# Will this change to a Trainium2 kernel pass its check?

The kernel runs 3 model parts in a row (vith, minicpm2, bitnet) on the 8 cores of one Trainium2 chip. It is written with Tile and Bass and kept as a source tree under src/, which a build step joins into one file. The check builds it, runs it in the instruction-level simulator with the race detector on, and compares the outputs with a reference. The source before the change passes.

## The change

~~~diff
--- a/src/minicpm2/tables.py
+++ b/src/minicpm2/tables.py
@@ -14,19 +14,20 @@
     scale = k.sb["m_scale"]
     g.memset(scale[:], SCALE)
     g.affine_select(out=scale[:, 1:2], in_=scale[:, 1:2], compare_op=ALU.is_ge, fill=1.0, base=-64, pattern=[[0, 1]], channel_multiplier=1)
-def turn(k):
+def turn(k, turn_banks):
     nc, trig = k.nc, k.sb["m_trig"]
     for c in range(2):
         v = k.dve.mark(nc.vector.tensor_copy(trig[:, c, :, 32:64], trig[:, c, :, 0:32]))
         wait(nc.vector, k.dve, v)
         v = k.dve.mark(nc.vector.tensor_copy(trig[:, c, :, 64:128], trig[:, c, :, 0:64]))
         wait(nc.tensor, k.dve, v)
-        ps = k.bank16(c, 128, 512)
+        ps = k.bank16(turn_banks[c], 128, 512)
         for i in range(4):
             tr = nc.tensor.transpose(ps[:, i * 128 : (i + 1) * 128], trig[:, c, i, :], k.sb["ident"][:])
         wait(nc.scalar, k.pe, k.pe.mark(tr))
         k.act.mark(nc.scalar.copy(k.sb[("m_cos", "m_sin")[c]][:], ps))
+        yield
     k.dve.mark(nc.vector.memset(k.sb["m_p"][:], 0.0))
-    k.finish(pe=[0, 1, "m_trig", "ident"], dve=["m_trig", "m_p"], act=[0, 1, "m_cos", "m_sin"])
+    k.finish(pe=[*turn_banks, "m_trig", "ident"], dve=["m_trig", "m_p"], act=[*turn_banks, "m_cos", "m_sin"])
     yield
 
--- a/src/schedule.py
+++ b/src/schedule.py
@@ -26,10 +26,8 @@
     weave(k, "warm_start", warm(k, 3, 1, 8))
 def _vith(k, stream):
     k.stage = "v_qkv"
-    weave(k, "v_qkv0", v_qkv.run(k, V0), (stream.beside(6), 0, 1))
-    weave(k, "v_qkv1", v_qkv.run(k, V1), (stream.beside(5), 0, 1))
-    weave(k, "m_tables", m_tables.turn(k))
-    weave(k, "b_tables", b_tables.build(k))
+    weave(k, "v_qkv0", v_qkv.run(k, V0), (stream.beside(6), 0, 1), (m_tables.turn(k, banks.TURNS), 2, 1))
+    weave(k, "v_qkv1", v_qkv.run(k, V1), (stream.beside(5), 0, 1), (b_tables.build(k), 1, 1))
     k.stage = "v_attn"
     mixed = {}
     weave(k, "v_attn", v_attention.run(k, mixed), (stream.beside(10), 0, 1), (warm(k, banks.SUM, 3, 4), 0, 1), (warm(k, banks.SUM, 7, 1), 3, 1), (by(3, v_oproj.run(k, V0, mixed=mixed)), 7, 1))
~~~

## Review

The diff passes banks.TURNS to m_tables.turn and weaves it with v_qkv0, and weaves b_tables.build with v_qkv1. Where are TURNS, bank16, finish, weave and the table functions defined and used in src/?

~~~text
$ grep -rnE 'TURNS|turn_banks|def bank16|def bank|def finish|def weave|def mark|def wait|m_tables|b_tables|m_trig|m_cos|m_sin|"m_p"' src
src/minicpm2/output.py:10:def finish(k, part, half=None):
src/minicpm2/output.py:14:def turn(k, part, turn_banks, half=None):
src/minicpm2/output.py:17:    yield from rows.turn(k, out, k.sb[f"m_y{part.name}"][:, t, :], turn_banks, 8 if half is None else 3)
src/minicpm2/tables.py:7:        engine.dma_start(k.sb["m_trig"][:, c, :, 0:32], k.ins[name][:, :].rearrange("(i t) c -> t i c", t=128))
src/minicpm2/tables.py:18:    nc, trig = k.nc, k.sb["m_trig"]
src/minicpm2/tables.py:28:        k.act.mark(nc.scalar.copy(k.sb[("m_cos", "m_sin")[c]][:], ps))
src/minicpm2/tables.py:29:    k.dve.mark(nc.vector.memset(k.sb["m_p"][:], 0.0))
src/minicpm2/tables.py:30:    k.finish(pe=[0, 1, "m_trig", "ident"], dve=["m_trig", "m_p"], act=[0, 1, "m_cos", "m_sin"])
src/minicpm2/plan.py:19:    ("m_trig", (128, 2, 4, 128), BF16, "start", "v_qkv"),
src/minicpm2/plan.py:20:    ("m_cos", (128, TOKENS), BF16, "start", "m_c"),
src/minicpm2/plan.py:21:    ("m_sin", (128, TOKENS), BF16, "start", "m_c"),
src/minicpm2/plan.py:30:    ("m_p", (128, 3, TOKENS), BF16, "v_qkv", "b_oproj"),
src/minicpm2/attention.py:41:    yield from attention.run(k, units, sb["m_p"], sb["m_stat"], mixes, by_act=lambda u: u % 2 == 0)
src/minicpm2/attention.py:42:    banks, names = attention.used_banks(units), [f"m_pt{n}", "m_p", "m_stat"]
src/minicpm2/qkv.py:16:    t1 = k.dve.mark(nc.vector.scalar_tensor_tensor(sb["m_t1"][:, i, 0:n], ps, sb["m_scale"][:, i : i + 1], sb["m_cos"][:, part.cols], op0=ALU.mult, op1=ALU.mult))
src/minicpm2/qkv.py:24:    v = k.dve.mark(nc.vector.scalar_tensor_tensor(sb["m_t2"][:, i, 0:n], ps, sb["m_scale"][:, i : i + 1], sb["m_sin"][:, part.cols], op0=ALU.mult, op1=ALU.mult))
src/minicpm2/qkv.py:65:        dve=[0, 1, "m_t1", "m_t2", "m_q01", "m_kq", "m_v", "m_cos", "m_sin", "m_scale"],
src/schedule.py:1:from src.bitnet import cache as b_cache, down as b_down, mix as b_mix, mlp as b_mlp, norms as b_norms, oproj as b_oproj, qkv as b_qkv, rope as b_rope, scores as b_scores, tables as b_tables
src/schedule.py:6:from src.minicpm2 import attention as m_attention, mlp as m_mlp, norms as m_norms, oproj as m_oproj, output as m_output, qkv as m_qkv, tables as m_tables
src/schedule.py:20:    m_tables.load(k, k.nc.sync)
src/schedule.py:21:    b_tables.load(k, k.nc.sync)
src/schedule.py:22:    m_tables.build(k)
src/schedule.py:31:    weave(k, "m_tables", m_tables.turn(k))
src/schedule.py:32:    weave(k, "b_tables", b_tables.build(k))
src/schedule.py:129:        weave(k, f"m_rowsc{first}", m_output.turn(k, C, banks.TURNS, half=first))
src/common/section.py:6:    def mark(self, inst):
src/common/section.py:10:def wait(engine, line, count):
src/common/section.py:33:def weave(k, name, main, *others):
src/common/banks.py:7:TURNS = (6, 7)
src/common/attention.py:6:    return (*banks.SCORES[: len(units)], *banks.TURNS[: len(units)])
src/common/attention.py:40:        ps = k.bank16(banks.TURNS[u % 2], 128, len(unit.starts) * unit.rows)
src/common/attention.py:46:        src = k.bank16(banks.TURNS[u % 2], 128, len(unit.starts) * unit.rows).rearrange("p (c n) -> p c n", n=unit.rows)
src/common/attention.py:53:        pending.append((u % 2, mixes[u](banks.TURNS[u % 2])))
src/common/kernel.py:9:    def bank(self, i, rows, cols, row0=0, col0=0):
src/common/kernel.py:11:    def bank16(self, i, rows, cols, row0=0, col0=0):
src/common/kernel.py:14:    def finish(self, **used):
src/vith/output.py:6:def finish(k, part):
src/vith/output.py:9:def turn(k, part, turn_banks):
src/vith/output.py:10:    yield from rows.turn(k, _rows(k, part), k.sb[f"v_y{part.name}"][:], turn_banks)
src/bitnet/scores.py:48:def run(k, key_banks, row_banks, turn_banks):
(43 lines in all)
~~~

The grep showed TURNS = (6, 7) at src/common/banks.py:7, weave at src/common/section.py:33, and bank16 and finish in src/common/kernel.py. What do mark, wait and weave do with counts, and when are others stepped?

~~~text
$ cat -n src/common/section.py | sed -n '1,60p'
1	from contextlib import contextmanager
2	SETS = 3
3	class Line:
4	    def __init__(self, tc, name):
5	        self.sem, self.count = tc.alloc_semaphore(name), 0
6	    def mark(self, inst):
7	        inst.then_inc(self.sem, 1)
8	        self.count += 1
9	        return self.count
10	def wait(engine, line, count):
11	    if count:
12	        engine.wait_ge(line.sem, count)
13	class Lines:
14	    def __init__(self, tc):
15	        self.sets = [{n: Line(tc, f"{n}{i}") for n in ("pe", "act", "dve", "pool")} for i in range(SETS)]
16	        self.turn = 0
17	    def next(self):
18	        self.turn += 1
19	        lines = self.sets[self.turn % SETS]
20	        for line in lines.values():
21	            line.count = 0
22	        return lines
23	@contextmanager
24	def section(k, name):
25	    lines = k.lines.next()
26	    k.pe, k.act, k.dve, k.pool = (lines[n] for n in ("pe", "act", "dve", "pool"))
27	    k.done = {}
28	    with k.tc.tile_critical(name=name, done=k.done):
29	        yield
30	        for line in lines.values():
31	            if line.count:
32	                k.done.setdefault((line.sem, line.count), [])
33	def weave(k, name, main, *others):
34	    with section(k, name):
35	        for i, _ in enumerate(main):
36	            for stage, first, every in others:
37	                if i >= first and (i - first) % every == 0:
38	                    next(stage, None)
39	        for stage, _, _ in others:
40	            for _ in stage:
41	                pass
~~~

The grep showed that TURNS is (6, 7) at src/common/banks.py:7, so turn would move from banks 0 and 1 to banks 6 and 7. Which other names in that file cover banks 6 and 7?

~~~text
$ cat -n src/common/banks.py | sed -n '1,30p'
1	PRODUCTS = (0, 1)
2	WIDE = (0, 1, 3, 4)
3	HIGH = (3, 4, 5, 6)
4	SUM = 2
5	LN_STAT = 7
6	SCORES = (3, 4, 5)
7	TURNS = (6, 7)
8	B_QKV, B_OPROJ = 0, 7
9	B_ROPE = (0, 1)
10	B_KEYS, B_ROWS, B_BACK = (2, 3), (4, 5), (6, 7)
11	B_MIX = (7, 5)
12	B_GATE, B_UP, B_HID = 4, 5, 6
13	B_DOWN = 7
~~~

The first grep pointed to bank16 at line 11 and finish at line 14 of src/common/kernel.py. What memory does bank16 address, and which order does finish declare for the names it is given?

~~~text
$ cat -n src/common/kernel.py | sed -n '1,60p'
1	from src.common.hw import BF16
2	from src.common.section import Lines
3	class Kernel:
4	    def __init__(self, tc, ins, outs, arena):
5	        self.tc, self.nc, self.ins, self.outs = tc, tc.nc, ins, outs
6	        self.sb, self.banks = arena, arena.banks
7	        self.lines = Lines(tc)
8	        self.dram = {}
9	    def bank(self, i, rows, cols, row0=0, col0=0):
10	        return self.banks[i][row0 : row0 + rows, col0 : col0 + cols]
11	    def bank16(self, i, rows, cols, row0=0, col0=0):
12	        view = self.banks[i][row0 : row0 + rows, :].bitcast(BF16)
13	        return view[:, col0 : col0 + cols]
14	    def finish(self, **used):
15	        for name, things in used.items():
16	            line = getattr(self, name)
17	            assert line.count, name
18	            listed = self.done.setdefault((line.sem, line.count), [])
19	            listed.extend((self.banks[t] if isinstance(t, int) else self.sb[t])[:] for t in things)
20	    def named(self, *aps):
21	        return [self.sb.name_of[ap.tensor.name] for ap in aps]
~~~

The grep placed the weaves of m_tables.turn and b_tables.build at src/schedule.py:31-32. What runs before and after them, and which stream is beside v_qkv?

~~~text
$ cat -n src/schedule.py | sed -n '1,60p'
1	from src.bitnet import cache as b_cache, down as b_down, mix as b_mix, mlp as b_mlp, norms as b_norms, oproj as b_oproj, qkv as b_qkv, rope as b_rope, scores as b_scores, tables as b_tables
2	from src.common import banks, consts, vectors
3	from src.common.matmul import by, warm
4	from src.common.parts import A, B, C, V0, V1
5	from src.common.section import weave
6	from src.minicpm2 import attention as m_attention, mlp as m_mlp, norms as m_norms, oproj as m_oproj, output as m_output, qkv as m_qkv, tables as m_tables
7	from src.vith import attention as v_attention, embed, mlp as v_mlp, norms as v_norms, oproj as v_oproj, output as v_output, qkv as v_qkv
8	STAGES = ["start", "v_qkv", "v_attn", "v_mlp", "m_ab", "m_c", "b_attn", "b_oproj", "b_mlp", "tail", "end"]
9	def _start(k, stream):
10	    embed.load(k)
11	    embed.load_vectors(k)
12	    weave(k, "vectors_clear", vectors.clear(k))
13	    consts.build(k)
14	    stream.now(3)
15	    vectors.load(k)
16	    weave(k, "embed", embed.turn(k))
17	    for half in (V0, V1):
18	        weave(k, f"v_first{half.name}", v_norms.first(k, half))
19	        v_norms.share(k, half)
20	    m_tables.load(k, k.nc.sync)
21	    b_tables.load(k, k.nc.sync)
22	    m_tables.build(k)
23	    weave(k, "vectors", vectors.turn(k, 3))
24	    for half in (V0, V1):
25	        weave(k, f"v_bias{half.name}", v_norms.add_bias(k, half, "vith_b_o"))
26	    weave(k, "warm_start", warm(k, 3, 1, 8))
27	def _vith(k, stream):
28	    k.stage = "v_qkv"
29	    weave(k, "v_qkv0", v_qkv.run(k, V0), (stream.beside(6), 0, 1))
30	    weave(k, "v_qkv1", v_qkv.run(k, V1), (stream.beside(5), 0, 1))
31	    weave(k, "m_tables", m_tables.turn(k))
32	    weave(k, "b_tables", b_tables.build(k))
33	    k.stage = "v_attn"
34	    mixed = {}
35	    weave(k, "v_attn", v_attention.run(k, mixed), (stream.beside(10), 0, 1), (warm(k, banks.SUM, 3, 4), 0, 1), (warm(k, banks.SUM, 7, 1), 3, 1), (by(3, v_oproj.run(k, V0, mixed=mixed)), 7, 1))
36	    v_oproj.share(k, V0)
37	    weave(k, "v_oproj1", v_oproj.run(k, V1, banks=banks.HIGH))
38	    v_oproj.share(k, V1)
39	    weave(k, "v_norm0", v_norms.second(k, V0))
40	    v_norms.share(k, V0)
41	    keys = [(lo, min(60, lo + 8), (5, 6, 3, 4)[i % 4], i % 2 == 0) for i, lo in enumerate(range(0, 60, 8))]
42	    weave(k, "v_norm1", b_cache.turns(k, keys), (v_norms.second(k, V1), 2, 1), (m_mlp.clear(k), 7, 1))
43	    v_norms.share(k, V1)
44	    k.stage = "v_mlp"
45	    weave(k, "v_up0", v_mlp.up(k, V0), (stream.beside(3), 0, 1))
46	    weave(k, "v_down0", v_mlp.down(k, V0))
47	    v_oproj.share(k, V0)
48	    weave(k, "v_up1", v_mlp.up(k, V1, banks=banks.HIGH[:2]))
49	    weave(k, "v_down1", v_mlp.down(k, V1, every=5), (_v0_to_m(k), 1, 1), (stream.beside(3), 0, 1))
50	    m_norms.share(k, A)
51	    m_norms.share(k, B)
52	    v_oproj.share(k, V1)
53	def _v0_to_m(k):
54	    yield from v_output.finish(k, V0)
55	    for part in (A, B):
56	        yield from m_norms.first(k, part, k.dve.count)
57	def _v1_to_m(k):
58	    yield from v_output.finish(k, V1)
59	    yield from m_norms.first(k, C, k.dve.count)
60	def _minicpm2(k, stream):
~~~

Banks 6 and 7 are TURNS; LN_STAT is 7 and HIGH has 6; the two functions join v_qkv sections, whose shared count k.dve restarts per section. src/schedule.py:7 names v_qkv as src/vith/qkv.py: which banks does it write, and does it wait on counts that interleaved marks would alter?

~~~text
$ cat -n src/vith/qkv.py | sed -n '1,60p'
1	from src.common.banks import PRODUCTS, SUM
2	from src.common.hw import ALU, FN
3	from src.common.matmul import pipeline
4	from src.common.section import wait
5	from src.common.vectors import column
6	from src.vith.config import DIM, HEADS, SCALE, TILES
7	ORDER = [("v_wv", "vith_b_v", "v_vt"), ("v_wq", "vith_b_q", "v_q"), ("v_wk", "vith_b_k", "v_k")]
8	def run(k, part):
9	    nc, sb, vec = k.nc, k.sb, k.sb["vec"]
10	    h = sb[f"v_hall{part.name}"][:].rearrange("p r (t n) -> p r t n", n=part.width)
11	    jobs = [(w, column(b).start + j, out, j) for w, b, out in ORDER for j in range(HEADS)]
12	    groups = [(DIM, part.count, [[(sb[w][:, t, j * DIM : (j + 1) * DIM], h[:, :, t, :]) for t in range(TILES)]]) for w, _, _, j in jobs]
13	    def take(g, ps, v):
14	        _, b, out, j = jobs[g]
15	        dst, bias = sb[out][:, j, part.cols], vec[0:DIM, b : b + 1]
16	        if out == "v_q":
17	            wait(nc.vector, k.pe, v)
18	            return k.dve, k.dve.mark(nc.vector.tensor_scalar(dst, ps, bias, SCALE, op0=ALU.add, op1=ALU.mult))
19	        wait(nc.scalar, k.pe, v)
20	        return k.act, k.act.mark(nc.scalar.activation(dst, ps, FN.Identity, bias=bias))
21	    yield from pipeline(k, groups, PRODUCTS, take)
22	    first = part.first // 128
23	    turned = k.bank16(SUM, 128, 2 * HEADS * DIM)
24	    wait(nc.tensor, k.act, 2)
25	    for c in range(2):
26	        for j in range(HEADS):
27	            at = (c * HEADS + j) * DIM
28	            tr = nc.tensor.transpose(turned[:, at : at + DIM], sb["v_vt"][:, j, part.first + c * 128 : part.first + (c + 1) * 128], sb["ident"][0:DIM, 0:DIM])
29	    v = k.pe.mark(tr)
30	    wait(nc.vector, k.pe, v)
31	    k.dve.mark(nc.vector.tensor_copy(sb["v_v"][:, first : first + 2, :], turned.rearrange("p (c d) -> p c d", c=2)))
32	    k.finish(
33	        pe=[*PRODUCTS, SUM, f"v_hall{part.name}", "v_wq", "v_wk", "v_wv", "v_vt", "ident"],
34	        act=[*PRODUCTS, "v_vt", "v_k", "vec"],
35	        dve=[*PRODUCTS, SUM, "v_q", "v_v", "vec"],
36	    )
37	    yield
~~~

src/vith/qkv.py uses banks 0, 1 and 2, and line 24 waits for a fixed k.act count of 2, which interleaved copies could alter. Line 3 imports pipeline from src/common/matmul.py: when does it yield, and are its counts stored from marks or computed?

~~~text
$ cat -n src/common/matmul.py | sed -n '1,60p'
1	from src.common.section import wait
2	def pipeline(k, groups, banks, take, every=None, lag=0):
3	    assert lag < len(banks)
4	    pe, free, filled, issued = k.nc.tensor, {}, [], 0
5	    def evacuate():
6	        g, ps, count = filled.pop(0)
7	        free[banks[g % len(banks)]] = take(g, ps, count)
8	    for g, (rows, cols, products) in enumerate(groups):
9	        bank = banks[g % len(banks)]
10	        if bank in free:
11	            wait(pe, *free[bank])
12	        ps = k.bank(bank, rows, cols * len(products))
13	        for i, steps in enumerate(products):
14	            for s, (lhsT, rhs) in enumerate(steps):
15	                mm = pe.matmul(ps[:, i * cols : (i + 1) * cols], lhsT=lhsT, rhs=rhs, start=s == 0, stop=s == len(steps) - 1)
16	                issued += 1
17	                if every and issued % every == 0 and (s < len(steps) - 1 or i < len(products) - 1):
18	                    yield
19	        filled.append((g, ps, k.pe.mark(mm)))
20	        if len(filled) > lag:
21	            evacuate()
22	        yield
23	    while filled:
24	        evacuate()
25	def by(steps, stage):
26	    for i, _ in enumerate(stage):
27	        if i % steps == steps - 1:
28	            yield
29	def warm(k, bank, steps, count):
30	    for step in range(steps):
31	        for _ in range(count):
32	            mm = k.nc.tensor.matmul(k.bank(bank, 128, 512), lhsT=k.sb["ident"][:], rhs=k.sb["filler"][:], start=True, stop=True)
33	        k.pe.mark(mm)
34	        if step == steps - 1:
35	            k.finish(pe=[bank, "ident", "filler"])
36	        yield
~~~

pipeline, as src/vith/qkv.py:21 calls it, evacuates each group before it yields and waits on counts that take returns, so those follow interleaving; the fixed 2 in src/vith/qkv.py:24 stays. b_tables is imported from src/bitnet at src/schedule.py:1: which banks, tiles, and fixed or stored counts does build use, and does it yield?

~~~text
$ cat -n src/bitnet/tables.py | sed -n '1,60p'
1	from src.common.hw import ALU
2	from src.common.section import wait
3	def load(k, engine):
4	    for c, name in enumerate(("bitnet_cos", "bitnet_sin")):
5	        for at in (0, 64):
6	            engine.dma_start(k.sb["b_trig"][at : at + 64, c : c + 1], k.ins[name][:, :].rearrange("o e -> e o"))
7	def build(k):
8	    v, sb = k.nc.vector, k.sb
9	    sgn, rot = sb["b_sgn"], sb["b_rot"]
10	    wait(v, k.dve, k.dve.mark(v.tensor_copy(sgn[:], sb["b_trig"][:])))
11	    wait(v, k.dve, k.dve.mark(v.tensor_scalar(sgn[64:128, 1:2], sgn[64:128, 1:2], -1.0, None, op0=ALU.mult)))
12	    wait(v, k.dve, k.dve.mark(v.tensor_scalar(rot[:], sb["swap"][:], sgn[:, 1:2], None, op0=ALU.mult)))
13	    k.dve.mark(v.scalar_tensor_tensor(rot[:], sb["ident"][:], sgn[:, 0:1], rot[:], op0=ALU.mult, op1=ALU.add))
14	    k.finish(dve=["b_sgn", "b_trig", "b_rot", "swap", "ident"])
15	    yield
~~~

b_tables.build issues DVE work alone, waits on its own returned counts, and yields once; it uses no bank. What are the plan's stages of b_sgn, b_rot, b_trig, m_p and m_trig, how large is HEADS, and where are beside and the arena?

~~~text
$ grep -rnE '^(HEADS|DIM|TILES)|, HEADS|"b_(sgn|rot|trig)"|"(start|v_qkv)", "|"v_qkv"\)|def beside|def now|class Stream|class Arena|"swap",|"ident",|"filler",|"v_(q|k|v|vt)",' src
src/minicpm2/config.py:3:TILES = WIDTH // 128
src/minicpm2/config.py:5:HEADS = 3
src/minicpm2/config.py:6:DIM = 64
src/minicpm2/plan.py:4:from src.minicpm2.config import DIM, HEADS, HIDDEN, HID_TILES, PART_TILES, TILES, WIDTH
src/minicpm2/plan.py:11:    ("m_wqkv", (128, TILES, PARTS), BF16, "v_qkv", "m_c"),
src/minicpm2/plan.py:17:    ("m_turn", (128, 128), BF16, "start", "m_c"),
src/minicpm2/plan.py:18:    ("m_scale", (128, 2), F32, "start", "m_c"),
src/minicpm2/plan.py:19:    ("m_trig", (128, 2, 4, 128), BF16, "start", "v_qkv"),
src/minicpm2/plan.py:20:    ("m_cos", (128, TOKENS), BF16, "start", "m_c"),
src/minicpm2/plan.py:21:    ("m_sin", (128, TOKENS), BF16, "start", "m_c"),
src/minicpm2/plan.py:30:    ("m_p", (128, 3, TOKENS), BF16, "v_qkv", "b_oproj"),
src/minicpm2/plan.py:51:        (f"m_pt{_n}", (128, HEADS, max(PART_TILES[_n]) + 1, _p.count), BF16, *_attn),
src/minicpm2/attention.py:3:from src.minicpm2.config import DIM, HEADS, PART_TILES, TILE_SIZES, TILE_STARTS
src/minicpm2/attention.py:44:        pe=[*banks, *names, *(["m_q01"] if set(heads) - {2} else []), *(["m_kq"] if set(heads) - {1} else []), *(["m_k2"] if set(heads) - {0} else []), "m_v", "ident", "causal"],
src/minicpm2/qkv.py:63:        pe=[0, 1, f"m_hall{part.name}", "m_wqkv", "m_turn", "m_raw", "m_kq", "m_vt", "swap", "ident"],
src/schedule.py:8:STAGES = ["start", "v_qkv", "v_attn", "v_mlp", "m_ab", "m_c", "b_attn", "b_oproj", "b_mlp", "tail", "end"]
src/common/norm.py:5:_LIVES = (("v0", "start", "v_mlp"), ("v1", "start", "v_mlp"), ("ma", "v_mlp", "m_ab"), ("mb", "v_mlp", "b_attn"), ("mc", "m_ab", "b_mlp"), ("b", "m_c", "end"))
src/common/arena.py:35:class Arena:
src/common/stream.py:15:class Stream:
src/common/stream.py:35:    def now(self, count):
src/common/stream.py:39:    def beside(self, count, each=1, behind="pe"):
src/common/rows.py:16:        k.finish(pe=["ident", b, *k.named(y)], **{name: [b, *k.named(out)]})
src/common/consts.py:5:    ("ident", (128, 128), BF16, "start", "end"),
src/common/consts.py:6:    ("ident32", (128, 128), F32, "start", "end"),
src/common/consts.py:7:    ("swap", (128, 128), BF16, "start", "end"),
src/common/consts.py:8:    ("ones", (128, 128), BF16, "start", "end"),
src/common/consts.py:9:    ("one32", (128, 1), F32, "start", "end"),
src/common/consts.py:10:    ("filler", (128, 512), BF16, "start", "end"),
src/common/consts.py:11:    ("eps", (128, 1), F32, "start", "end"),
src/common/consts.py:12:    ("causal", (128, 128), BF16, "start", "end"),
src/common/consts.py:23:    for name in ("ident", "ident32"):
src/common/vectors.py:10:ENTRIES = [("vec_rows", (128, 128), BF16, "start", "start"), ("vec", (128, TOTAL), F32, "start", "end")]
src/common/matmul.py:35:            k.finish(pe=[bank, "ident", "filler"])
src/common/residual.py:16:    k.finish(pe=[bank, "ident", *k.named(rs)], dve=[bank, *k.named(x, *([copy16] if copy16 is not None else []))])
src/vith/config.py:3:TILES = WIDTH // 128
src/vith/config.py:4:HEADS = 2
src/vith/config.py:5:DIM = 80
src/vith/plan.py:4:from src.vith.config import DIM, HEADS, HIDDEN, HID_TILES, MINE, TILES, WIDTH
src/vith/plan.py:12:    ("v_wq", (128, TILES, MINE), BF16, "start", "v_qkv"),
src/vith/plan.py:13:    ("v_wk", (128, TILES, MINE), BF16, "start", "v_qkv"),
(85 lines in all)
~~~

HEADS is 2 in src/vith/config.py, so the v part of the ORDER list gives two k.act marks; m_p starts at v_qkv and m_trig ends there; the lines shown leave out the b_sgn and b_rot entries. src/common/stream.py:39 has beside with behind="pe": does it wait on counts of this section, and on which queue?

~~~text
$ cat -n src/common/stream.py | sed -n '1,60p'
1	from src.common.section import section
2	RING = 6
3	class Load:
4	    def __init__(self, name, src, stage, view=lambda t: t[:], cut=1):
5	        self.name, self.src, self.stage, self.view, self.cut = name, src, stage, view, cut
6	    def pieces(self):
7	        return [(self, i) for i in range(self.cut)]
8	    def operands(self, k, i):
9	        dst, src = self.view(k.sb[self.name]), self.src(k)
10	        if self.cut == 1:
11	            return dst, src
12	        n = dst.shape[1]
13	        lo, hi = i * n // self.cut, (i + 1) * n // self.cut
14	        return dst[:, lo:hi], src[:, lo:hi]
15	class Stream:
16	    def __init__(self, k, loads, stages):
17	        self.k, self.stages = k, stages
18	        self.queue = [piece for load in loads for piece in load.pieces()]
19	        self.issued, self.counts = 0, {}
20	        self.ring = [k.tc.alloc_semaphore(f"load{i}") for i in range(RING)]
21	    def _issue(self):
22	        k, (load, i) = self.k, self.queue.pop(0)
23	        assert self.stages.index(load.stage) <= self.stages.index(k.stage), f"{load.name} is not due in {k.stage}"
24	        if self.counts.get("section") is not k.done:
25	            self.counts = {"section": k.done}
26	        slot = self.issued % RING
27	        sem, before = self.ring[slot], self.counts.get(slot, 0)
28	        if before:
29	            k.nc.sync.wait_ge(sem, before)
30	        dst, src = load.operands(k, i)
31	        k.nc.sync.dma_start(dst, src).then_inc(sem, 16)
32	        self.counts[slot] = before + 16
33	        k.done.setdefault((sem, before + 16), []).append(k.sb[load.name][:])
34	        self.issued += 1
35	    def now(self, count):
36	        for _ in range(count):
37	            with section(self.k, f"load_{self.issued}"):
38	                self._issue()
39	    def beside(self, count, each=1, behind="pe"):
40	        k = self.k
41	        line = getattr(k, behind)
42	        while not line.count:
43	            yield
44	        while count > 0:
45	            k.nc.sync.wait_ge(line.sem, line.count)
46	            for _ in range(min(each, count)):
47	                self._issue()
48	            count -= each
49	            yield
~~~

beside waits on sync for PE counts already marked in the same section, and loads only what is due in k.stage. The stage lists of b_sgn, b_rot and b_trig are still unread, and m_p starts at v_qkv: how do src/common/arena.py and the plan decide who may share bytes in v_qkv?

~~~text
$ grep -rnE '"b_(sgn|rot|trig)", \(|\.index\(|tile\(|overlap|alive|lives|< *last|last *<|first *<=|release|_pool\(|bufs=' src
src/common/arena.py:13:        a, b = stages.index(first), stages.index(last)
src/common/stream.py:23:        assert self.stages.index(load.stage) <= self.stages.index(k.stage), f"{load.name} is not due in {k.stage}"
src/vith/embed.py:18:        tr = k.nc.tensor.transpose(ps[:, t * OWN : (t + 1) * OWN], tile(t), k.sb["ident"][0:OWN, 0:OWN])
src/build.py:112:            self.edit(n.lineno, line.index(n.name.encode(), line.index(b"class " if isinstance(n, ast.ClassDef) else b"def ", n.col_offset) + 4), n.name, self.prefix + n.name)
src/bitnet/plan.py:18:    ("b_trig", (128, 2), BF16, "start", "v_qkv"),
src/bitnet/plan.py:19:    ("b_sgn", (128, 2), F32, "start", "v_qkv"),
src/bitnet/plan.py:20:    ("b_rot", (128, 128), BF16, "start", "b_attn"),
~~~

b_trig and b_sgn live from start to v_qkv and b_rot from start to b_attn; src/common/arena.py:13 turns first and last into stage indices. Is the last stage inclusive there, so that m_p, m_trig and the v_qkv tiles cannot share bytes, and how are the banks allocated?

~~~text
$ cat -n src/common/arena.py | sed -n '1,60p'
1	from concourse import mybir
2	from src.common.hw import BF16, F32
3	ALIGN = 64
4	SPARE = 1024
5	def bytes_of(shape, dtype):
6	    n = mybir.dt.size(dtype)
7	    for d in shape[1:]:
8	        n *= d
9	    return -(-n // ALIGN) * ALIGN
10	def lay(entries, stages, base, limit):
11	    spans = {}
12	    for order, (name, shape, dtype, first, last) in enumerate(entries):
13	        a, b = stages.index(first), stages.index(last)
14	        assert a <= b and name not in spans, name
15	        spans[name] = (bytes_of(shape, dtype), a, b, order)
16	    queue = sorted(spans, key=lambda n: (-(spans[n][2] - spans[n][1]) * spans[n][0], spans[n][3]))
17	    for _ in range(50):
18	        placed, out = [], {}
19	        for name in queue:
20	            size, a, b, _ = spans[name]
21	            at = base
22	            for lo, hi in sorted((lo, hi) for lo, hi, c, d in placed if not (d < a or b < c)):
23	                if lo - at >= size:
24	                    break
25	                at = max(at, hi)
26	            if at + size > limit:
27	                break
28	            placed.append((at, at + size, a, b))
29	            out[name] = at
30	        else:
31	            return out, max(hi for _, hi, _, _ in placed)
32	        queue.remove(name)
33	        queue.insert(max(0, len(out) // 2), name)
34	    raise AssertionError(f"{name}: no room for {size} bytes")
35	class Arena:
36	    def __init__(self, nc, entries, stages):
37	        base = -(-nc.sbuf_base // ALIGN) * ALIGN
38	        at, top = lay(entries, stages, base, nc.sbuf_usable_end - SPARE)
39	        self.slab = nc.alloc_sbuf_tensor("arena", [128, (top - nc.sbuf_base) // 2], BF16)
40	        self.sb = {e[0]: nc.alloc_sbuf_tensor_at(e[0], list(e[1]), e[2], offset=at[e[0]]) for e in entries}
41	        self.name_of = {t.name: n for n, t in self.sb.items()}
42	        self.banks = [nc.alloc_psum_tensor(f"bank{i}", [128, 512], F32) for i in range(8)]
43	    def __getitem__(self, name):
44	        return self.sb[name]
~~~

src/common/arena.py:22 compares inclusive stage ends, so tiles that both live in v_qkv get separate bytes, and line 42 allocates eight separate PSUM banks. The library code for sections was not read, so cross-section waits stay open. Does the changed kernel pass when the check runs it?

## Verdict

1. The change moves m_tables.turn into section v_qkv0, from banks 0 and 1 to banks 6 and 7, and b_tables.build into v_qkv1. Before, each had a section of its own.
2. Banks: src/vith/qkv.py uses PRODUCTS (0, 1) and SUM (2); TURNS is (6, 7) at src/common/banks.py:7. No bank is shared, and finish lists turn_banks.
3. The heaviest risk is the fixed wait for k.act 2 at src/vith/qkv.py:24. HEADS is 2 and the v jobs come first, so pipeline steps 0 and 1 mark ACT 1 and 2. weave starts turn at step 2, after that step's group: its copies mark ACT 3 and 4. Count 2 still means both v_vt writes. build marks DVE alone.
4. The other counts waited for in qkv, pipeline, turn and build come from mark's return value, so interleaving shifts them consistently; stream.beside reads line.count (src/common/stream.py:45). With 6 and 5 loads on a ring of 6, stream's own waits in these two sections are for PE marks already issued. Every wait in the section follows its increment in program order, so no cycle appears there.
5. Bytes: m_trig, m_p, b_trig, b_sgn and b_rot live in v_qkv, and src/common/arena.py:22 keeps overlapping stages apart, ends included.
6. finish runs after the last accesses it lists: turn at step 4, build at step 1.
7. Open: the section waits on earlier loads and the reuse of three semaphore sets after two sections vanish. That library code was not read. Reuse still comes every third section (src/common/section.py:19), so it likely holds.

Forecast: passes.

## The check

~~~text
tile_stack_vith_minicpm2_bitnet.py: 50 modules, 1741 lines
Relative error of output 0 in the simulator: 3.357e-03
Relative error of output 1 in the simulator: 3.805e-03
Relative error of output 2 in the simulator: 6.495e-03
1 passed
~~~

## What the pass rests on

The check passed. The fixed k.act wait carries little, as PE already waits before group 3 for the second v_vt evacuation through free at src/common/matmul.py:10-11. The bank choice remains as the stronger guard: what does the check report when turn goes back to banks 0 and 1 while it stays woven into v_qkv0?

Banks 6 and 7 keep the transposes of turn away from PRODUCTS. With banks 0 and 1, the transposes at step 2 fill bank 0 after group 2 was evacuated by DVE, and ACT copies bank 0 to m_cos. For bank 0, group 4 waits through free for the DVE evacuation of group 2, and pipeline does not know of the ACT copy. No wait then orders the group 4 matmul after that copy; group 5 and the m_sin copy in bank 1 stand likewise.

~~~diff
--- a/src/schedule.py
+++ b/src/schedule.py
@@ -26,7 +26,7 @@
     weave(k, "warm_start", warm(k, 3, 1, 8))
 def _vith(k, stream):
     k.stage = "v_qkv"
-    weave(k, "v_qkv0", v_qkv.run(k, V0), (stream.beside(6), 0, 1), (m_tables.turn(k, banks.TURNS), 2, 1))
+    weave(k, "v_qkv0", v_qkv.run(k, V0), (stream.beside(6), 0, 1), (m_tables.turn(k, banks.PRODUCTS), 2, 1))
     weave(k, "v_qkv1", v_qkv.run(k, V1), (stream.beside(5), 0, 1), (b_tables.build(k), 1, 1))
     k.stage = "v_attn"
     mixed = {}
~~~

The build should succeed and the run should likely stop with a PsumBankConflict on bank 0, between the PE matmul of group 4 and the ACT copy to m_cos.

~~~text
tile_stack_vith_minicpm2_bitnet.py: 50 modules, 1741 lines
E   concourse.bass_interp.WorkerRaceCondition: Worker process crashed during simulation: 1 (exit code 1), 2 (exit code 1), 3 (exit code 1), 4 (exit code 1), 5 (exit code 1), 6 (exit code 1), 7 (exit code 1), 8 (exit code 1)
E   Worker 1 raised bass_rust.PsumBankConflict: PSUM bank conflict (core 0): PE WRITE(bank0) and the earlier Activation READ(bank0) both use PSUM bank 0, partitions 0-31, and nothing orders them: the earlier instruction is Activation instruction #13 and engine PE is only synchronized with Activation instructions through #12. Two engines may not access one 2048-byte PSUM bank within the same 32-partition quadrant at the same time, reads included and whether or not their bytes overlap (here partitions 0-127 on Activation and 0-79 on PE): the bank is one single-ported RAM per partition and the hardware does not arbitrate. On trn2 the NEFF runs to completion and NRT reports TRAINIUM_NC_ERROR_TYPE_PSUM_COLLISION (NRT_EXEC_COMPLETED_WITH_ERR, code 1004), a colliding read can return corrupted data and a colliding Activation or DVE write is mostly dropped; measured for every pairing of a PE write, an Activation read or write and a DVE read or write in one block, clean across quadrants and across banks. Order the two with a semaphore wait, or put them on different banks. (neuron-cc's schedule
E   Prior Instruction I-546 : ACT TensorCopy wait:S[pe0]>=6 out=[dt.bfloat16@timed_kernel/m_cos_167_set:[[512, 128], [1, 512]]] in=[dt.bfloat16@bank0_set:[[1024, 128], [1, 512]]]  update:S[act0]++1 layer=timed_kernel
E   Current Instruction I-573 :  PE Matmult wait:S[load2]>=16 out=[dt.float32@bank0_set:[[512, 80], [1, 256]]] in=[dt.bfloat16@timed_kernel/v_hall0_141_set:[[2560, 128], [320, 8], [1, 32]], dt.bfloat16@timed_kernel/v_wk_123_set:[[1600, 128], [1, 80]]] start_tensor_calc=True stop_tensor_calc=False tile_size=(128, 128) tile_position=(0, 0)  layer=timed_kernel
E   Prior READ AP: PhysicalAccessPattern(ap=[[1024, 128], [1, 512]], offset=0, dtype=dt.bfloat16, dynamic_ap_info=None, memref='bank0', memsetref='bank0_set', shape_register=None, bass_ap=None)
E   Current WRITE AP: PhysicalAccessPattern(ap=[[512, 80], [1, 256]], offset=0, dtype=dt.float32, dynamic_ap_info=None, memref='bank0', memsetref='bank0_set', shape_register=None, bass_ap=None)
E   Prior Instruction Traceback:
E     File "test_sim_stack_vith_minicpm2_bitnet.py", line 1161, in test_tile_stack_vith_minicpm2_bitnet
E       _rtest()
E     File "test_sim_stack_vith_minicpm2_bitnet.py", line 867, in test_tile_stack_vith_minicpm2_bitnet
E       _ret = tile_stack_vith_minicpm2_bitnet_kernel(tc, ins, outs)
E     File "src/main.py:20, in tile_stack_vith_minicpm2_bitnet_kernel
E       schedule__run(k, common_stream__Stream(k, vith_plan__LOADS + bitnet_plan__KEYS + minicpm2_plan__LOADS + bitnet_plan__LOADS, schedule__STAGES))
E     File "src/schedule.py:132, in schedule__run
E       schedule___vith(k, stream)
E     File "src/schedule.py:29, in schedule___vith
E       common_section__weave(k, "v_qkv0", vith_qkv__run(k, common_parts__V0), (stream.beside(6), 0, 1), (minicpm2_tables__turn(k, common_banks__PRODUCTS), 2, 1))
E     File "src/common/section.py:38, in common_section__weave
E       next(stage, None)
E     File "src/minicpm2/tables.py:28, in minicpm2_tables__turn
E       k.act.mark(nc.scalar.copy(k.sb[("m_cos", "m_sin")[c]][:], ps))
E   Current Instruction Traceback:
E     File "test_sim_stack_vith_minicpm2_bitnet.py", line 1161, in test_tile_stack_vith_minicpm2_bitnet
E       _rtest()
E     File "test_sim_stack_vith_minicpm2_bitnet.py", line 867, in test_tile_stack_vith_minicpm2_bitnet
E       _ret = tile_stack_vith_minicpm2_bitnet_kernel(tc, ins, outs)
E     File "src/main.py:20, in tile_stack_vith_minicpm2_bitnet_kernel
E       schedule__run(k, common_stream__Stream(k, vith_plan__LOADS + bitnet_plan__KEYS + minicpm2_plan__LOADS + bitnet_plan__LOADS, schedule__STAGES))
E     File "src/schedule.py:132, in schedule__run
E       schedule___vith(k, stream)
E     File "src/schedule.py:29, in schedule___vith
E       common_section__weave(k, "v_qkv0", vith_qkv__run(k, common_parts__V0), (stream.beside(6), 0, 1), (minicpm2_tables__turn(k, common_banks__PRODUCTS), 2, 1))
E     File "src/common/section.py:35, in common_section__weave
E       for i, _ in enumerate(main):
E     File "src/vith/qkv.py:21, in vith_qkv__run
E       yield from common_matmul__pipeline(k, groups, common_banks__PRODUCTS, take)
E     File "src/common/matmul.py:15, in common_matmul__pipeline
E       mm = pe.matmul(ps[:, i * cols : (i + 1) * cols], lhsT=lhsT, rhs=rhs, start=s == 0, stop=s == len(steps) - 1)
E   (The other workers' errors are in this exception's `raised`, and on stderr.)
1 failed
~~~

## Why

In v_qkv0, m_tables.turn transposes m_trig into the banks it is given, and ACT copies them to m_cos and m_sin. With TURNS these are banks 6 and 7, apart from banks 0, 1 and 2 of src/vith/qkv.py, and the check passed. The last run changed this argument alone, to PRODUCTS: worker 1 raised PsumBankConflict, since nothing ordered a PE matmul (v_wk) writing bank 0 after the ACT copy to m_cos. The pipeline's waits at src/common/matmul.py:10-11 cover its own evacuations, not that copy. The runs do not isolate the start at step 2, the fixed k.act wait or the b_tables move.

In these runs turn woven beside the pipeline held on banks 6 and 7 and failed on the pipeline's banks 0 and 1, while before the change turn in its own section held on banks 0 and 1.

Read before the verdict: src/common/section.py:1-60, src/common/banks.py:1-30, src/common/kernel.py:1-60, src/schedule.py:1-60, src/vith/qkv.py:1-60, src/common/matmul.py:1-60, src/bitnet/tables.py:1-60, src/common/stream.py:1-60, src/common/arena.py:1-60.
